# Will this change to a Trainium2 kernel pass its check?

The kernel runs 3 model parts in a row (whispe, codegen350, persimmon) on the 8 cores of one Trainium2 chip. It is written with Tile and Bass and kept as a source tree under src/, which a build step joins into one file. The check builds it, runs it in the instruction-level simulator with the race detector on, and compares the outputs with a reference. The source before the change passes.

## The change

~~~diff
--- a/src/codegen350/flow.py
+++ b/src/codegen350/flow.py
@@ -11,7 +11,7 @@
 from src.persimmon import enter as enter3
 from src.persimmon.merge import Merge
 from src.whispe import finish as finish1
-WEIGHTS = 25.0
+WEIGHTS = 23.5
 def run(kit):
     kit.arena.stage("codegen350.run")
     with Channel(kit, finish1.buffers(kit) + buffers(kit) + enter3.buffers(kit), 4) as channel:
@@ -29,14 +29,14 @@
     span = lambda j: (j * BLOCK, BLOCK)
     keys, first = qkv.Turned(kit, attend.SHAPE, qkv.K, 0, TOKENS), qkv.Turned(kit, attend.SHAPE, qkv.Q, *span(FIRST))
     last, values = qkv.Turned(kit, attend.SHAPE, qkv.Q, *span(LAST)), qkv.Values(kit, attend.SHAPE, qkv.V, 0, TOKENS)
-    out += [gate] + keys.ops(0, turn.puts) + first.ops(1, turn.puts) + values.ops(4, turn.puts) + last.ops(20, turn.puts)
+    out += [gate] + keys.ops(0, turn.puts) + first.ops(1, turn.puts) + values.ops(4, turn.puts) + last.ops(20, turn.puts, 0.3)
     one, zero = attend.block(kit, FIRST), attend.block(kit, LAST)
     ups = [Up(kit, FIRST), Up(kit, LAST)]
     downs = [Down(kit, j, channel) for j in (FIRST, LAST)]
     enter = enter3.Enter(kit, channel)
     out += one.ops(2, [values.last], keys.puts + first.puts)
     out += ups[0].ops(9, 0.0, None, one.exps, turn.puts)
-    out += downs[0].ops(11, 0.0, ups[0].gelus + [one.last])
+    out += downs[0].ops(11, 0.0, ups[0].gelus[:1] + [one.last])
     out += enter.ops(12, downs[0].sent)
     out += zero.ops(20, [values.last], keys.puts + last.puts, ups[0].gelus)
     out += ups[1].ops(24, 0.1, ups[0], zero.exps, ())
--- a/src/codegen350/qkv.py
+++ b/src/codegen350/qkv.py
@@ -3,6 +3,7 @@
 from src.common.planner import ACT, DVE, PE, Op, act, dve, pe
 from src.common.softmax import ROWS
 Q, K, V = range(3)
+PER = 2
 class Projection:
     def __init__(self, kit, shape, i, first, n):
         self.kit, self.shape, self.i, self.n = kit, shape, i, n
@@ -10,13 +11,18 @@
     def weight(self, k):
         at = (self.i * KT + k) * P
         return self.kit.stream.get("codegen350.qkvo")[:, at : at + P]
-    def matmuls(self):
-        self.ps = self.kit.ps("codegen350.scores", self.shape.scores, (P, self.n))
-        for k in range(KT):
+    def matmuls(self, part):
+        if part == 0:
+            self.ps = self.kit.ps("codegen350.scores", self.shape.scores, (P, self.n))
+        for k in range(part * PER, (part + 1) * PER):
             rhs = self.kit.live.h[:, k, self.span]
             self.kit.nc.tensor.matmul(self.ps[:], lhsT=self.weight(k), rhs=rhs, start=k == 0, stop=k == KT - 1)
-    def op(self, rank, needs):
-        return Op(PE, pe(*[self.n] * KT), self.matmuls, list(needs), rank, pool="scores")
+    def parts(self, rank, needs, patience):
+        out = []
+        for part in range(KT // PER):
+            after = out[-1:] + needs[part * PER : (part + 1) * PER]
+            out.append(Op(PE, pe(*[self.n] * PER), lambda part=part: self.matmuls(part), after, rank, patience, None if part else "scores"))
+        return out
 class Turned(Projection):
     def angles(self):
         kit = self.kit
@@ -32,24 +38,26 @@
         (lo, hi), live = ROWS[h], self.kit.live
         out = (live.q if self.i == Q else live.k)[h][lo:hi, self.span]
         (self.kit.nc.vector.tensor_copy if h else self.kit.nc.scalar.copy)(out, self.out[lo:hi, :])
-    def ops(self, rank, needs):
-        mm = self.op(rank, needs)
-        by = Op(DVE, dve(self.n, 2), self.angles, [mm], rank, frees=[mm])
+    def ops(self, rank, needs, patience=0.0):
+        mm = self.parts(rank, needs, patience)
+        by = Op(DVE, dve(self.n, 2), self.angles, mm[-1:], rank, frees=mm[:1])
         add = Op(PE, pe(self.n, self.n), self.add, [by], rank, pool="keys")
         self.puts = [Op(DVE if h else ACT, dve(self.n) if h else act(self.n), lambda h=h: self.put(h), [add], rank, frees=[add]) for h in range(2)]
-        return [mm, by, add] + self.puts
+        return [*mm, by, add] + self.puts
 class Values(Projection):
-    def matmuls(self):
-        self.ps = self.kit.ps("codegen350.scores", self.shape.scores, (P, TILES, 2, HEAD))
-        for t in range(TILES):
-            for k in range(KT):
-                lhs = self.kit.live.h[:, k, t * P : (t + 1) * P]
-                self.kit.nc.tensor.matmul(self.ps[:, t], lhsT=lhs, rhs=self.weight(k), start=k == 0, stop=k == KT - 1)
+    def matmuls(self, t):
+        if t == 0:
+            self.ps = self.kit.ps("codegen350.scores", self.shape.scores, (P, TILES, 2, HEAD))
+        for k in range(KT):
+            lhs = self.kit.live.h[:, k, t * P : (t + 1) * P]
+            self.kit.nc.tensor.matmul(self.ps[:, t], lhsT=lhs, rhs=self.weight(k), start=k == 0, stop=k == KT - 1)
     def put(self):
         out, src = self.kit.live.v[:].rearrange("p t h e -> p (t h) e"), self.ps[:].rearrange("p t h e -> p (t h) e")
         self.kit.nc.vector.tensor_copy(out[:, :, :HEAD], src)
     def ops(self, rank, needs):
-        mm = Op(PE, pe(*[P] * (KT * TILES)), self.matmuls, list(needs), rank, pool="scores")
-        self.last = Op(DVE, dve(TOKENS), self.put, [mm], rank, frees=[mm])
-        return [mm, self.last]
+        mm = []
+        for t in range(TILES):
+            mm.append(Op(PE, pe(*[P] * KT), lambda t=t: self.matmuls(t), mm[-1:] + list(needs), rank, 0.0, None if t else "scores"))
+        self.last = Op(DVE, dve(TOKENS), self.put, mm[-1:], rank, frees=mm[:1])
+        return mm + [self.last]
 
--- a/src/common/norms.py
+++ b/src/common/norms.py
@@ -7,9 +7,13 @@
         self.raw, self.mv = kit.sb(name + ".raw"), kit.sb(name + ".mv")
         self.mean, self.var, self.eps, self.neg, self.rstd, self.shift = (self.mv[lo:hi, i : i + 1] for i in range(6))
     def stats(self, parts):
+        for c, part in enumerate(parts):
+            self.part(c, part)
+        self.whole()
+    def part(self, c, x):
+        self.kit.nc.vector.bn_stats(self.raw[self.lo : self.hi, c, :], x)
+    def whole(self):
         nc, rows = self.kit.nc, slice(self.lo, self.hi)
-        for c, part in enumerate(parts):
-            nc.vector.bn_stats(self.raw[rows, c, :], part)
         nc.vector.bn_aggr(self.mv[rows, 0:2], self.raw[rows])
         nc.vector.tensor_scalar(self.eps, self.var, EPS, None, ALU.add)
     def total(self, x, junk):
--- a/src/persimmon/enter.py
+++ b/src/persimmon/enter.py
@@ -25,13 +25,14 @@
         norm, n = self.norm, self.n
         self.kit.live.sum = {}
         totals = self.totals = [Op(PE, pe(*[COLS] * 3), lambda i=i: finish2.run(self.kit, FIRST, i, RINGS[i]), [got], rank, pool=POOLS[i]) for i in range(2)]
-        stats = Op(DVE, 1.5, lambda: norm.stats([self.part(0), self.part(1)]), totals, rank)
-        root = Op(POOL, 0.75, norm.root, [stats], rank)
+        stats = [Op(DVE, 0.65, lambda i=i: norm.part(i, self.part(i)), [totals[i]], rank) for i in range(2)]
+        stats.append(Op(DVE, 0.35, norm.whole, list(stats), rank))
+        root = Op(POOL, 0.75, norm.root, stats[-1:], rank)
         centers = [Op(DVE, dve(COLS), lambda: norm.center(n[LO:HI, :COLS], self.part(0)), [root], rank)]
         centers.append(Op(ACT, act(COLS), lambda: norm.center_act(n[LO:HI, COLS:], self.part(1)), [root], rank))
         self.sent = Op(NET, net(0.5), self.send, centers, rank)
         keeps = [Op(DVE if i else ACT, dve(COLS) if i else act(COLS), lambda i=i: finish2.keep(self.kit, FIRST, i), centers, rank + 1, frees=[totals[i]]) for i in range(2)]
-        return [*totals, stats, root, *centers, self.sent, *keeps, Op(POOL, 1.1, self.double, keeps, rank + 5)]
+        return [*totals, *stats, root, *centers, self.sent, *keeps, Op(POOL, 1.1, self.double, keeps, rank + 5)]
 def turn(kit):
     nc, live = kit.nc, kit.live
     live.ng = kit.sb("persimmon.h")
--- a/src/persimmon/merge.py
+++ b/src/persimmon/merge.py
@@ -28,8 +28,8 @@
     def ops(self, rank, ready, needs):
         out, tens = [], []
         for k in range(KT):
-            a = Op(ACT, act(HIDDEN), lambda k=k: self.scale(k), [], rank, 0.3, ready=ready + k)
-            out += [a, Op(DVE, 1.35, lambda k=k: self.add(k), [a], rank, 0.3)]
+            a = Op(ACT, act(HIDDEN), lambda k=k: self.scale(k), [], rank, 0.4, ready=ready + k)
+            out += [a, Op(DVE, 1.35, lambda k=k: self.add(k), [a], rank, 0.4)]
         for m in range(HT):
             tens.append(Op(PE, 0.45, lambda m=m: self.products(m), list(needs) + tens[-1:], rank, 0.3, ready=ready + KT))
         return out + tens + [Op(DVE, 0.15, self.bias, list(tens), rank)]
--- a/src/whispe/begin.py
+++ b/src/whispe/begin.py
@@ -26,10 +26,10 @@
     for j in range(BLOCKS):
         block = norm_a.Block(kit, j)
         ops += block.ops(ops[:1])
-        q, k, v = qkv.block(kit, j, block.puts)
-        ops += q + k + v
-        queries.append(q[1:])
-        keys += k[1:]
+        mine, q, k, v = qkv.block(kit, j, block.puts)
+        ops += mine
+        queries.append(q)
+        keys += k
         values += v
         roots = block.roots
     ones = Op(POOL, 1.6, lambda: softmax.ones(kit, kit.nc.gpsimd.memset), list(roots), 25)
--- a/src/whispe/qkv.py
+++ b/src/whispe/qkv.py
@@ -3,18 +3,20 @@
 from src.common.softmax import ROWS
 from src.whispe.attend import SHAPE
 Q, K, V = range(3)
+ORDER = ((0, 4, 1, 5), (2, 6, 3, 7))
 class Projection:
     def __init__(self, kit, i, at, n):
         self.kit, self.i, self.span = kit, i, slice(at, at + n)
         self.t = at // P
-    def matmuls(self):
+    def matmuls(self, parts):
         nc, h, w = self.kit.nc, self.kit.live.h, self.kit.stream.get("whispe.qkv")
         n = self.span.stop - self.span.start
-        self.ps = self.kit.ps("whispe.scores", SHAPE.scores, (P, 2, HEAD) if self.i == V else (P, n))
-        for k in range(KT):
+        if 0 in parts:
+            self.ps = self.kit.ps("whispe.scores", SHAPE.scores, (P, 2, HEAD) if self.i == V else (P, n))
+        for k in (k for part in parts for k in ORDER[part]):
             weight, tokens = w[:, (self.i * KT + k) * P : (self.i * KT + k + 1) * P], h[:, k, self.span]
             lhs, rhs = (tokens, weight) if self.i == V else (weight, tokens)
-            nc.tensor.matmul(self.ps[:], lhsT=lhs, rhs=rhs, start=k == 0, stop=k == KT - 1)
+            nc.tensor.matmul(self.ps[:], lhsT=lhs, rhs=rhs, start=k == ORDER[0][0], stop=k == ORDER[1][-1])
     def put(self, h):
         nc, live, (lo, hi) = self.kit.nc, self.kit.live, ROWS[h]
         dst, bias = (live.q, "whispe_b_q") if self.i == Q else (live.k, "whispe_b_k")
@@ -28,12 +30,17 @@
         self.kit.nc.vector.tensor_tensor(self.kit.live.v[:, self.t, :, :HEAD], self.ps[:], bias, ALU.add)
     def ops(self, needs, rank):
         n = self.span.stop - self.span.start
-        mm = Op(PE, pe(*[n] * KT), self.matmuls, needs, rank, pool="scores")
         if self.i == V:
-            return [mm, Op(DVE, dve(P), self.put_values, [mm], rank, frees=[mm])]
-        return [mm] + [Op(DVE if h else ACT, dve(n) if h else act(n), lambda h=h: self.put(h), [mm], rank, frees=[mm]) for h in range(2)]
+            mm = Op(PE, pe(*[n] * KT), lambda: self.matmuls((0, 1)), needs, rank, pool="scores")
+            self.puts = [Op(DVE, dve(P), self.put_values, [mm], rank, frees=[mm])]
+            return [mm] + self.puts
+        a = Op(PE, pe(*[n] * (KT // 2)), lambda: self.matmuls((0,)), [needs[k] for k in ORDER[0]], rank, pool="scores")
+        b = Op(PE, pe(*[n] * (KT // 2)), lambda: self.matmuls((1,)), [a] + [needs[k] for k in ORDER[1]], rank)
+        self.puts = [Op(DVE if h else ACT, dve(n) if h else act(n), lambda h=h: self.put(h), [b], rank, frees=[a]) for h in range(2)]
+        return [a, b] + self.puts
 def block(kit, j, needs):
-    q, k = (Projection(kit, i, j * BLOCK, BLOCK).ops(needs, 2 * j + 2) for i in (Q, K))
-    v = [op for t in range(BLOCK // P) for op in Projection(kit, V, j * BLOCK + t * P, P).ops(needs, 11)]
-    return q, k, v
+    parts = [Projection(kit, i, j * BLOCK, BLOCK) for i in (Q, K)]
+    parts += [Projection(kit, V, j * BLOCK + t * P, P) for t in range(BLOCK // P)]
+    ops = [op for p in parts for op in p.ops(needs, 11 if p.i == V else 2 * j + 2)]
+    return ops, parts[0].puts, parts[1].puts, [op for p in parts[2:] for op in p.puts]
 
~~~

## Review

Nothing has been printed yet beyond the diff. Its hunk in src/codegen350/flow.py cuts the needs of downs[0] from all ups[0].gelus to the first one. The question for this read of flow.py: which ops are built, in which order and with which needs, and from where Up and Down are imported?

~~~text
$ cat -n src/codegen350/flow.py | sed -n '1,60p'
1	from src.codegen350 import attend, qkv
2	from src.codegen350.down import Down, buffers
3	from src.codegen350.config import TOKENS
4	from src.codegen350.enter import Turn
5	from src.codegen350.flow_dims import FIRST, LAST
6	from src.codegen350.up import Up
7	from src.common import planner
8	from src.common.dims import BLOCK
9	from src.common.exchange import Channel
10	from src.common.planner import SP, Op
11	from src.persimmon import enter as enter3
12	from src.persimmon.merge import Merge
13	from src.whispe import finish as finish1
14	WEIGHTS = 25.0
15	def run(kit):
16	    kit.arena.stage("codegen350.run")
17	    with Channel(kit, finish1.buffers(kit) + buffers(kit) + enter3.buffers(kit), 4) as channel:
18	        planner.emit(ops(kit, channel), {**attend.SHAPE.pools()})
19	def ops(kit, channel):
20	    live = kit.live
21	    live.hid, live.mix = kit.sb("codegen350.hid"), kit.sb("codegen350.mix")
22	    turn = Turn(kit)
23	    out = turn.ops(0)
24	    def behind():
25	        kit.stream.pump(4, gate=live.gate2)
26	        finish1.send(kit, channel, live.gate2)
27	        finish1.store(kit)
28	    gate = Op(SP, 0.0, behind, out[:1])
29	    span = lambda j: (j * BLOCK, BLOCK)
30	    keys, first = qkv.Turned(kit, attend.SHAPE, qkv.K, 0, TOKENS), qkv.Turned(kit, attend.SHAPE, qkv.Q, *span(FIRST))
31	    last, values = qkv.Turned(kit, attend.SHAPE, qkv.Q, *span(LAST)), qkv.Values(kit, attend.SHAPE, qkv.V, 0, TOKENS)
32	    out += [gate] + keys.ops(0, turn.puts) + first.ops(1, turn.puts) + values.ops(4, turn.puts) + last.ops(20, turn.puts)
33	    one, zero = attend.block(kit, FIRST), attend.block(kit, LAST)
34	    ups = [Up(kit, FIRST), Up(kit, LAST)]
35	    downs = [Down(kit, j, channel) for j in (FIRST, LAST)]
36	    enter = enter3.Enter(kit, channel)
37	    out += one.ops(2, [values.last], keys.puts + first.puts)
38	    out += ups[0].ops(9, 0.0, None, one.exps, turn.puts)
39	    out += downs[0].ops(11, 0.0, ups[0].gelus + [one.last])
40	    out += enter.ops(12, downs[0].sent)
41	    out += zero.ops(20, [values.last], keys.puts + last.puts, ups[0].gelus)
42	    out += ups[1].ops(24, 0.1, ups[0], zero.exps, ())
43	    out += downs[1].ops(26, 0.1, ups[1].gelus + [zero.last])
44	    out.append(Op(SP, 0.0, lambda: kit.stream.pump(4, gate=live.gate3), enter.totals))
45	    out += Merge(kit).ops(18, WEIGHTS, [enter.sent])
46	    return out
~~~

Lines 2 and 6 of flow.py import Down from src/codegen350/down.py and Up from src/codegen350/up.py; line 39 passes ups[0].gelus plus one.last as needs, all of which become the first gelu plus one.last. The question for down.py: how does Down.ops spread these needs over its matmuls, and which tile do they read?

~~~text
$ cat -n src/codegen350/down.py | sed -n '1,60p'
1	from src.codegen350.attend import POOLS, RINGS
2	from src.codegen350.config import BLOCKS, HT
3	from src.common.dims import COLS, KT, P, WIDTH
4	from src.common.planner import ACT, DVE, NET, PE, Op, act, dve, net, pe
5	def buffers(kit):
6	    kit.live.got = [kit.sb("codegen350.got") for _ in range(BLOCKS)]
7	    return [t[:] for t in kit.live.got]
8	class Down:
9	    def __init__(self, kit, j, channel):
10	        self.kit, self.j, self.channel, self.ps = kit, j, channel, {}
11	        self.part = kit.sb("codegen350.part")
12	    def matmuls(self, t, n):
13	        kit, live = self.kit, self.kit.live
14	        w_o = kit.stream.get("codegen350.qkvo")[:, 3 * KT * P : 4 * KT * P]
15	        down = kit.stream.get("codegen350.down").rearrange("p (k c) -> p k c", c=WIDTH)
16	        rows, cols = slice(t * P, (t + 1) * P), slice(n * COLS, (n + 1) * COLS)
17	        ps = self.ps[t, n] = kit.ps(*RINGS[n], (P, COLS))
18	        for m in range(HT):
19	            kit.nc.tensor.matmul(ps[:], lhsT=live.hid[:, m, self.j, rows], rhs=down[:, m, cols], start=m == 0, stop=False)
20	        kit.nc.tensor.matmul(ps[:], lhsT=live.mix[:, self.j, rows], rhs=w_o[:, cols], start=False, stop=True)
21	    def put(self, t, n):
22	        out = self.part[:, t, n * COLS : (n + 1) * COLS]
23	        (self.kit.nc.scalar.copy if n else self.kit.nc.vector.tensor_copy)(out, self.ps[t, n][:])
24	    def send(self):
25	        self.channel.swap(self.kit.live.got[self.j][:], self.part[:], "R (S p) t c -> S (R p) t c")
26	    def ops(self, rank, patience, needs):
27	        out, puts = [], []
28	        for t in range(2):
29	            for n in range(WIDTH // COLS):
30	                mm = Op(PE, pe(*[COLS] * (HT + 1)), lambda t=t, n=n: self.matmuls(t, n), list(needs), rank, patience, POOLS[n])
31	                puts.append(Op(ACT if n else DVE, act(COLS) if n else dve(COLS), lambda t=t, n=n: self.put(t, n), [mm], rank, frees=[mm]))
32	                out.append(mm)
33	        self.sent = Op(NET, net(1.0), self.send, list(puts), rank)
34	        return out + puts + [self.sent]
~~~

In down.py lines 18-20 each matmul op reads live.hid at every m in range(HT), plus live.mix, while line 30 takes the needs as given. Hazards: a hid read before its gelu wrote it; an engine queue that blocks. The question, from ups[0].gelus in flow.py: how many gelus does Up build, what does each write, and in which order are they chained?

~~~text
$ cat -n src/codegen350/up.py | sed -n '1,50p'
1	from src.codegen350.config import HIDDEN, HT
2	from src.common.dims import ACTF, BLOCK, KT, P
3	from src.common.planner import ACT, PE, TABLE, Op, act, pe
4	BANKS = (6, 7)
5	class Up:
6	    def __init__(self, kit, j):
7	        self.kit, self.j, self.ps = kit, j, {}
8	    def matmuls(self, m, part):
9	        kit, b = self.kit, m // 2
10	        w = kit.stream.get("codegen350.up").rearrange("p (k c) -> p k c", c=HIDDEN)
11	        if m % 2 == part == 0:
12	            self.ps[b] = kit.ps("codegen350.up", [BANKS[b]], (P, 2, BLOCK))
13	        for k in range(part * KT // 2, (part + 1) * KT // 2):
14	            rhs = kit.live.h[:, k, self.j * BLOCK : (self.j + 1) * BLOCK]
15	            kit.nc.tensor.matmul(self.ps[b][:, m % 2, :], lhsT=w[:, k, m * P : (m + 1) * P], rhs=rhs, start=k == 0, stop=k == KT - 1)
16	    def gelu(self, m):
17	        out, bias = self.kit.live.hid[:, m, self.j, :], self.kit.vecs.col("codegen350_b_up", m)
18	        self.kit.nc.scalar.activation(out, self.ps[m // 2][:, m % 2, :], ACTF.Gelu_apprx_tanh, bias=bias)
19	    def ops(self, rank, patience, before, exps, needs):
20	        out, self.gelus = [], []
21	        for m in range(HT):
22	            for part in range(2):
23	                after = out[-1:] + list(needs) + (before.gelus[m // 2 * 2 : m // 2 * 2 + 2] if before else [])
24	                out.append(Op(PE, pe(*[BLOCK] * (KT // 2)), lambda m=m, part=part: self.matmuls(m, part), after, rank, patience))
25	        for m, mm in enumerate(out[1::2]):
26	            cost = act(BLOCK) + (TABLE if exps and m == 0 else 0.0)
27	            self.gelus.append(Op(ACT, cost, lambda m=m: self.gelu(m), [mm] + list(exps) + self.gelus[-1:], rank + 1))
28	        return out + self.gelus
~~~

In up.py lines 25-27 each gelu m in range(HT) writes live.hid[:, m, j] on ACT and waits for its own matmul and the previous gelu, so the first gelu covers m=0 alone. Both files import Op from src/common/planner.py. The question there: how does emit order ops, by needs alone or also by estimated times, rank and patience?

~~~text
$ cat -n src/common/planner.py | sed -n '1,80p'
1	from collections import defaultdict
2	from dataclasses import dataclass, field
3	PE, ACT, DVE, POOL, SP, NET = "PE", "ACT", "DVE", "POOL", "SP", "NET"
4	HOP = 0.08
5	TABLE = 1.3
6	def pe(*columns):
7	    return sum(n / 1950 + 0.01 for n in columns)
8	def act(n, count=1):
9	    return count * (0.2 + n * 0.00083)
10	def dve(n, count=1):
11	    return count * (0.08 + n * 0.00104)
12	def net(megabytes):
13	    return 3.5 + 3 * megabytes
14	@dataclass(eq=False)
15	class Op:
16	    engine: str
17	    cost: float
18	    emit: object
19	    after: list = field(default_factory=list)
20	    rank: float = 0.0
21	    patience: float = 0.0
22	    pool: str = None
23	    frees: list = field(default_factory=list)
24	    ready: float = 0.0
25	def order(ops, pools):
26	    end, busy, takes, freed_by = {}, defaultdict(float), defaultdict(list), {}
27	    for op in ops:
28	        for taker in op.frees:
29	            freed_by[taker] = op
30	    left, out = list(ops), []
31	    def start(op):
32	        if any(a not in end for a in op.after):
33	            return None
34	        at = max([busy[op.engine], op.ready] + [end[a] + (HOP if a.engine != op.engine else 0.0) for a in op.after])
35	        if op.pool and len(takes[op.pool]) >= pools[op.pool]:
36	            last = freed_by[takes[op.pool][-pools[op.pool]]]
37	            if last not in end:
38	                return None
39	            at = max(at, end[last] + HOP)
40	        return at
41	    while left:
42	        starts = [(at + op.patience, op.rank, at, i) for i, op in enumerate(left) if (at := start(op)) is not None]
43	        assert starts, "the stage's work waits for itself"
44	        _, _, at, i = min(starts)
45	        op = left.pop(i)
46	        end[op] = busy[op.engine] = at + op.cost
47	        if op.pool:
48	            takes[op.pool].append(op)
49	        out.append((at, op))
50	    out.sort(key=lambda x: x[0])
51	    return out, max(end.values())
52	def emit(ops, pools):
53	    ordered, length = order(ops, pools)
54	    for _, op in ordered:
55	        op.emit()
56	    print("PLAN", len(ops), round(length, 1), [round(at, 1) for at, op in ordered if op.engine == NET])
57	    return length
~~~

In planner.py lines 50-55 ops are emitted sorted by modelled start, so an op without a need may be emitted ahead of the writer. The question, from attend.block and one.last in flow.py: which lines define block, last, exps, SHAPE and the pools?

~~~text
$ grep -rnE 'self\.(last|exps)\b|^def block|class Shape|class Block|^SHAPE|^POOLS|^RINGS|def pools|^(HT|KT|P|BLOCK|BLOCKS|HIDDEN|TOKENS|TILES|COLS|WIDTH|HEAD|FIRST|LAST)\b.*=|^FIRST, LAST|^class .*Attend|^class .*Attention' src
src/schedule.py:12:FIRST, LAST = STAGES[0], STAGES[-1]
src/common/dims.py:2:P = 128
src/common/dims.py:5:BLOCK = 256
src/common/dims.py:8:WIDTH = 1024
src/common/dims.py:9:KT = WIDTH // P
src/common/dims.py:10:HEAD = 64
src/common/dims.py:11:COLS = 512
src/common/heads.py:8:class Shape:
src/common/heads.py:24:    def pools(self):
src/common/heads.py:93:class Block:
src/common/heads.py:111:        self.exps = []
src/common/heads.py:118:            self.exps += ex
src/common/heads.py:125:            self.last = Op(NET, 0.0, lambda: self.send(self.j, self.rows), [div], rank + 1)
src/common/heads.py:126:            return out + [div, self.last]
src/common/heads.py:128:        self.last = Op(ACT, act(BLOCK), lambda: self.put(self.j, self.turned), [turn], rank + 1, frees=[turn])
src/common/heads.py:129:        return out + [div, turn, self.last]
src/whispe/config.py:3:TOKENS = 768
src/whispe/config.py:4:BLOCKS = TOKENS // BLOCK
src/whispe/config.py:6:TILES = TOKENS // P
src/whispe/config.py:7:HIDDEN = 4096
src/whispe/norm_a.py:8:FIRST, NEXT = 3.4, 0.9
src/whispe/norm_a.py:40:class Block:
src/whispe/attend.py:4:SHAPE = heads.Shape("whispe", TOKENS, False, SCALE, scores=(0, 1, 2, 3), keys=(4, 5), mixed=6, row=7)
src/whispe/qkv.py:35:def block(kit, j, needs):
src/persimmon/config.py:4:HIDDEN = 1024
src/persimmon/config.py:5:HT = HIDDEN // P
src/codegen350/config.py:3:TOKENS = 512
src/codegen350/config.py:4:BLOCKS = TOKENS // BLOCK
src/codegen350/config.py:6:TILES = TOKENS // P
src/codegen350/config.py:7:HIDDEN = 512
src/codegen350/config.py:8:HT = HIDDEN // P
src/codegen350/flow_dims.py:1:FIRST, LAST = 1, 0
src/codegen350/attend.py:3:SHAPE = heads.Shape("codegen350", TOKENS, True, SCALE, scores=(0, 1), keys=(2, 3), mixed=4, row=5)
src/codegen350/attend.py:4:RINGS = (("codegen350.scores", SHAPE.scores), ("codegen350.keys", SHAPE.keys))
src/codegen350/attend.py:5:POOLS = ("scores", "keys")
src/codegen350/attend.py:6:def block(kit, j):
src/codegen350/qkv.py:53:        self.last = Op(DVE, dve(TOKENS), self.put, [mm], rank, frees=[mm])
src/codegen350/qkv.py:54:        return [mm, self.last]
~~~

src/common/heads.py holds Shape at line 8 and Block at 93, with exps at 111-118 and last at 125-129; HT is 512 // 128 = 4 from src/codegen350/config.py lines 7-8, so gelus 1 to 3 lost their edge. The question for heads.py lines 72-132: which ops and costs lie between the last exp and last, and on which engines?

~~~text
$ cat -n src/common/heads.py | sed -n '72,132p'
72	                exp(kit, p[:, i, i * P :], ps[:, i, i * P :], a.scale)
73	        else:
74	            exp(kit, p[:], ps[:], a.scale)
75	    def sums(self, block):
76	        a, h = self.a, self.h
77	        for i in range(STEPS):
78	            n = a.seen(STEPS * self.j + i) // P
79	            for t in range(n):
80	                lhs, rhs = self.tiles[t // 2][:, t % 2, i * P : (i + 1) * P], self.kit.live.v[:, t, h, : HEAD + 1]
81	                self.kit.nc.tensor.matmul(block.mixed[:, i, h, : HEAD + 1], lhsT=lhs, rhs=rhs, start=t == 0, stop=t == n - 1)
82	    def ops(self, rank, needs):
83	        cols = [sum(n for _, _, n in c) for c in self.chunks]
84	        score = [Op(PE, pe(n), lambda c=c: self.score(c), list(needs), rank, pool="scores") for c, n in enumerate(cols)]
85	        top = [Op(DVE, dve(n), lambda c=c: self.max(c), [score[c]], rank, frees=[score[c]]) for c, n in enumerate(cols)]
86	        if len(self.part) > 1:
87	            top.append(Op(DVE, 0.15, self.combine, list(top), rank))
88	        row = Op(PE, pe(P, P), self.row, list(top), rank, pool="row")
89	        copy = Op(ACT, act(BLOCK), self.copy, [row], rank, frees=[row])
90	        keys = [Op(PE, pe(BLOCK, BLOCK), lambda p=p: self.keys(p), [copy], rank, pool="keys") for p in range(self.pairs)]
91	        ex = [Op(ACT, act(2 * BLOCK), lambda p=p: self.exp(p), [keys[p]], rank, frees=[keys[p]]) for p in range(self.pairs)]
92	        return score + top + [row, copy] + keys + ex, ex
93	class Block:
94	    def __init__(self, kit, a, j, send=None, put=None):
95	        self.kit, self.a, self.j, self.send, self.put = kit, a, j, send, put
96	        self.units = [Unit(kit, a, j, h) for h in range(2)]
97	    def open(self):
98	        self.mixed, self.rows = self.kit.ps(self.a.name + ".mixed", [self.a.mixed], (P, STEPS, 2, PITCH)), self.kit.sb(self.a.name + ".rows")
99	        self.units[0].sums(self)
100	    def divide(self):
101	        groups = lambda ap: ap.rearrange("p i h e -> p (i h) e")
102	        mixed = self.mixed[:]
103	        out = self.rows[:].rearrange("p i (h e) -> p (i h) e", h=2)
104	        divide(self.kit, out, groups(mixed[:, :, :, :HEAD]), groups(mixed[:, :, :, HEAD : HEAD + 1]), self.kit.sb(self.a.name + ".rec"))
105	    def turn(self):
106	        self.turned = self.kit.ps(self.a.name + ".keys", self.a.keys, (P, STEPS, P), dtype=BF16)
107	        for i in range(STEPS):
108	            self.kit.nc.tensor.transpose(self.turned[:, i, :], self.rows[:, i, :], self.kit.consts.eye)
109	    def ops(self, rank, values=(), queries=(), table=()):
110	        out, sums = [], []
111	        self.exps = []
112	        for h, u in enumerate(self.units):
113	            mine, ex = u.ops(rank + h, queries)
114	            if table and h == 0:
115	                ex[0].cost += TABLE
116	            for op in ex:
117	                op.after += list(table)
118	            self.exps += ex
119	            n = sum(self.a.seen(STEPS * self.j + i) // P for i in range(STEPS))
120	            first = [sums[0]] if h else []
121	            sums.append(Op(PE, n * 0.035, (lambda: self.units[1].sums(self)) if h else self.open, ex + list(values) + first, rank + h, pool=None if h else "mixed"))
122	            out += mine + [sums[-1]]
123	        div = Op(DVE, 0.6, self.divide, list(sums), rank + 1, frees=[sums[0]])
124	        if self.send:
125	            self.last = Op(NET, 0.0, lambda: self.send(self.j, self.rows), [div], rank + 1)
126	            return out + [div, self.last]
127	        turn = Op(PE, pe(P, P), self.turn, [div], rank + 1, pool="keys")
128	        self.last = Op(ACT, act(BLOCK), lambda: self.put(self.j, self.turned), [turn], rank + 1, frees=[turn])
129	        return out + [div, turn, self.last]
~~~

No PLAN line has been printed so far, so the times are taken from the source. Two other hazards stand: Merge may start 1.5 earlier in the model than before (WEIGHTS 23.5), perhaps ahead of its weights, and split needs may index puts wrongly. The question: which lines pump or get weights, and which build puts?

~~~text
$ grep -rnE 'stream\.(get|pump|drop|free)|puts (\+)?=|puts\.append|HT \+|live\.gate[0-9]? =|"(codegen350|persimmon|whispe)\.(hid|mix|qkvo|up|down)"' src
src/whispe/flow.py:22:    kit.stream.pump(9)
src/whispe/flow.py:30:        kit.stream.pump(3)
src/whispe/norm_a.py:59:        self.puts = [Op(DVE if k // 4 else ACT, dve(BLOCK) if k // 4 else act(BLOCK), lambda k=k: self.put(k), flips + needs, PER * self.j + 1) for k in range(KT)]
src/whispe/plan.py:22:    Buf("whispe.mix", (P, KT, ROWS), BF16, OUT, OUT),
src/whispe/plan.py:30:    Buf("whispe.hid", (P, 4, ROWS), BF16, FFN, FFN, 3),
src/whispe/begin.py:12:    kit.stream.pump(1)
src/whispe/begin.py:15:    kit.stream.pump(2)
src/whispe/begin.py:19:    kit.stream.pump(2)
src/whispe/begin.py:21:    kit.stream.pump(AHEAD - 4)
src/whispe/ffn.py:8:    w = kit.stream.get(f"whispe.up{c}").rearrange("p (k c) -> p k c", c=CHUNK)
src/whispe/ffn.py:9:    ps, hid = kit.ps("whispe.up", UP, (P, PER, ROWS)), kit.sb("whispe.hid")
src/whispe/ffn.py:18:    w = kit.stream.get(f"whispe.down{c}").rearrange("p (k c) -> p k c", c=WIDTH)
src/whispe/ffn.py:26:    live.down = [kit.ps("whispe.down", [b], (ROWS, COLS)) for b in DOWN]
src/whispe/out_proj.py:29:    mix = kit.sb("whispe.mix")
src/whispe/out_proj.py:35:            w = kit.stream.get(f"whispe.o{k // (KT // 2)}").rearrange("p (k c) -> p k c", c=WIDTH)
src/whispe/qkv.py:11:        nc, h, w = self.kit.nc, self.kit.live.h, self.kit.stream.get("whispe.qkv")
src/persimmon/down.py:7:    w = kit.stream.get(f"persimmon.down{n}").rearrange("p (k c) -> p k c", c=COLS)
src/persimmon/down.py:9:        ps = kit.ps("persimmon.down", BANKS, (P, COLS))
src/persimmon/config.py:14:    return out + [Load(f"persimmon.down{n}", "persimmon.down", [down[:, :, n * COLS : (n + 1) * COLS]]) for n in range(IN // COLS)]
src/persimmon/flow.py:13:    kit.arena.stage("persimmon.up")
src/persimmon/flow.py:22:        kit.arena.stage("persimmon.down")
src/persimmon/merge.py:7:    slot = kit.stream.get(f"persimmon.up{k // PAIR}").rearrange("p (k c) -> p k c", c=HIDDEN)
src/persimmon/plan.py:4:STAGES = ["persimmon.up", "persimmon.down"]
src/persimmon/plan.py:17:    Buf("persimmon.hid", (P, HT, BLOCK), BF16, UP, DOWN),
src/persimmon/up.py:6:        live.hid3 = kit.sb("persimmon.hid")
src/persimmon/up.py:7:    ps = kit.ps("persimmon.up", BANKS, (P, BLOCK))
src/codegen350/down.py:14:        w_o = kit.stream.get("codegen350.qkvo")[:, 3 * KT * P : 4 * KT * P]
src/codegen350/down.py:15:        down = kit.stream.get("codegen350.down").rearrange("p (k c) -> p k c", c=WIDTH)
src/codegen350/down.py:27:        out, puts = [], []
src/codegen350/down.py:30:                mm = Op(PE, pe(*[COLS] * (HT + 1)), lambda t=t, n=n: self.matmuls(t, n), list(needs), rank, patience, POOLS[n])
src/codegen350/down.py:31:                puts.append(Op(ACT if n else DVE, act(COLS) if n else dve(COLS), lambda t=t, n=n: self.put(t, n), [mm], rank, frees=[mm]))
src/codegen350/config.py:16:        Load("codegen350.qkvo", "codegen350.run", [k_tiles("w_q"), k_tiles("w_k"), k_tiles("w_v"), k_tiles("w_o")]),
src/codegen350/config.py:17:        Load("codegen350.up", "codegen350.run", [k_tiles("w_up")]),
src/codegen350/config.py:18:        Load("codegen350.down", "codegen350.run", [k_tiles("w_down")]),
src/codegen350/flow.py:21:    live.hid, live.mix = kit.sb("codegen350.hid"), kit.sb("codegen350.mix")
src/codegen350/flow.py:25:        kit.stream.pump(4, gate=live.gate2)
src/codegen350/flow.py:44:    out.append(Op(SP, 0.0, lambda: kit.stream.pump(4, gate=live.gate3), enter.totals))
src/codegen350/plan.py:27:    Buf("codegen350.mix", (P, BLOCKS, BLOCK), BF16, RUN, RUN),
src/codegen350/plan.py:28:    Buf("codegen350.hid", (P, HT, BLOCKS, BLOCK), BF16, RUN, RUN),
src/codegen350/enter.py:32:                    kit.live.gate2 = mm
(47 lines in all)
~~~

The list names src/whispe/norm_a.py line 59, where puts follow k in range(KT), which fits needs[k] in whispe, and src/persimmon/merge.py line 7 for the Merge weights; it was cut at 40 of 47. The question for src/codegen350/enter.py, from gate2 there and Turn in flow.py: does puts[k] write h[:, k]?

~~~text
$ cat -n src/codegen350/enter.py | sed -n '1,60p'
1	from src.codegen350.attend import POOLS, RINGS
2	from src.codegen350.config import ROWS, TILES, TOKENS
3	from src.common.dims import ACTF, ALU, BF16, COLS, HALF, KT, P
4	from src.common.norms import Norm
5	from src.common.planner import ACT, DVE, PE, Op, act, dve, pe
6	from src.whispe import finish as finish1
7	PAIRS = KT // 2
8	def buffers(kit):
9	    kit.live.rows2 = kit.sb("codegen350.all")
10	    return [kit.live.rows2[:]]
11	def run(kit, channel):
12	    live = kit.live
13	    parts = [ps[:ROWS, :] for ps in live.down]
14	    norm, n = Norm(kit, "codegen350.ln", 0, ROWS), kit.sb("codegen350.n")
15	    norm.stats(parts)
16	    norm.root()
17	    norm.center(n[:, :COLS], parts[0])
18	    norm.center_act(n[:, COLS:], parts[1])
19	    channel.gather(live.rows2[:], n[:], "R (b i) c -> S (R i) b c", i=HALF)
20	    finish1.run(kit)
21	class Turn:
22	    def __init__(self, kit):
23	        self.kit, self.ps = kit, {}
24	        self.h = kit.live.h = kit.sb("codegen350.h")
25	    def flip(self, b):
26	        kit = self.kit
27	        self.ps[b] = kit.ps(*RINGS[b % 2], (P, 2, TOKENS), dtype=BF16)
28	        for k in (2 * b, 2 * b + 1):
29	            for t in range(TILES):
30	                mm = kit.nc.tensor.transpose(self.ps[b][:, k % 2, t * P : (t + 1) * P], kit.live.rows2[:, t, k * P : (k + 1) * P], kit.consts.eye)
31	                if k == t == 0:
32	                    kit.live.gate2 = mm
33	    def put(self, k):
34	        nc, src, vec = self.kit.nc, self.ps[k // 2][:, k % 2, :], self.kit.vecs
35	        g, b = vec.col("codegen350_g_a", k), vec.col("codegen350_b_a", k)
36	        if k % 2:
37	            nc.scalar.activation(self.h[:, k, :], src, ACTF.Identity, bias=b, scale=g)
38	        else:
39	            nc.vector.tensor_scalar(self.h[:, k, :], src, g, b, ALU.mult, ALU.add)
40	    def ops(self, rank):
41	        out, self.puts = [], []
42	        for b in range(PAIRS):
43	            flip = Op(PE, pe(*[P] * (2 * TILES)), lambda b=b: self.flip(b), [], rank, pool=POOLS[b % 2])
44	            out.append(flip)
45	            for k in (2 * b, 2 * b + 1):
46	                cost = act(TOKENS) if k % 2 else dve(TOKENS)
47	                self.puts.append(Op(ACT if k % 2 else DVE, cost, lambda k=k: self.put(k), [flip], rank, frees=[flip]))
48	        return out + self.puts
~~~

Lines 28-47 of enter.py show put(k) writing h[:, k] with puts in k order, so that hazard closes. Open: planner.py emits by start, so a Down matmul may precede gelu 2 or 3 that writes live.hid. The question for lib/concourse: what do Tile and the simulator do with a read of a tile part that nothing has written?

~~~text
$ grep -rnE '(uninit|unwritten|never written|not written|without.*writ|read before|stale|before.*writ)' lib/concourse
(library or docs, not printed)
~~~

The grep pointed to timeline_sim.py line 176, where the field check_uninitialized_reads of CoreConfig defaults to True; it did not show what Tile itself does when building such a read. The question for lib/concourse: which lines of the interpreter or of tile files act on check_uninitialized_reads or refuse a read with no writer?

~~~text
$ grep -rnE 'check_uninitialized|[Uu]ninitiali[sz]ed (read|mem|SBUF|tile)|no (prior )?(writer|producer)|(read|reads) .{0,30}(no write|has no|never|nothing)' lib/concourse
(library or docs, not printed)
~~~

The lines show the flag defaulting to true in bass_interp_rust.pyi at 453 and 1131, and none of them shows a refusal at build. The question, from kit.sb("codegen350.hid") in flow.py and Buf in the plan: which lines place such tiles, clear them or add edges when memory is taken over?

~~~text
$ grep -rnE 'def (sb|ps|stage|place|take|open|close|release)\b|tile_pool|\.tile\(|memset|add_dep|tile_wait|class (Arena|Kit|Buf)\b' src
src/common/kit.py:4:class Kit:
src/common/kit.py:10:    def sb(self, name):
src/common/kit.py:12:    def ps(self, name, banks, shape, **kw):
src/common/arena.py:6:class Buf:
src/common/arena.py:36:class Arena:
src/common/arena.py:45:    def open(self, stack):
src/common/arena.py:49:    def stage(self, name):
src/common/arena.py:52:    def take(self, name):
src/common/arena.py:56:        return self.sbuf.tile(list(b.shape), b.dtype, name=f"{name}_{n}".replace(".", "_"), offset=self.offsets[name, n % b.count])
src/common/arena.py:59:        return self.psum.tile(list(shape), dtype, name=f"{name}_{n}".replace(".", "_"), offset=index * BANK)
src/common/consts.py:48:        nc.vector.memset(self.ones[:], 1.0)
src/common/consts.py:49:        nc.vector.memset(self.power[:], -0.5)
src/common/softmax.py:15:def operands(kit, name, memset):
src/common/softmax.py:21:        memset(t[0][HEAD:P, :], 0.0)
src/common/softmax.py:22:        memset(t[1][0:HEAD, :], 0.0)
src/common/softmax.py:23:def ones(kit, memset):
src/common/softmax.py:25:        memset(kit.live.k[h][at : at + 1, :], 1.0)
src/common/softmax.py:26:    memset(kit.live.v[:, :, :, HEAD : HEAD + 1], 1.0)
src/common/heads.py:97:    def open(self):
src/whispe/flow.py:26:    softmax.operands(kit, "codegen350", kit.nc.gpsimd.memset)
src/whispe/flow.py:27:    softmax.ones(kit, kit.nc.gpsimd.memset)
src/whispe/begin.py:23:    softmax.operands(kit, "whispe", kit.nc.vector.memset)
src/whispe/begin.py:35:    ones = Op(POOL, 1.6, lambda: softmax.ones(kit, kit.nc.gpsimd.memset), list(roots), 25)
src/whispe/out_proj.py:13:    kit.nc.vector.memset(live.y1[0:OWN, WIDTH:], 0.0)
src/persimmon/flow.py:38:def close(kit, n, channel):
src/build.py:181:    def place(name):
~~~

The grep shows tiles placed by offset at src/common/arena.py line 56; none of the matched memsets names live.hid, and no added edge is in the list. The question for arena.py: does taking codegen350.hid give a fresh tile at an offset that other buffers may have used, with no writer to order an early read against gelu?

~~~text
$ cat -n src/common/arena.py | sed -n '1,62p'
1	from dataclasses import dataclass
2	from math import prod
3	from src.common.dims import BANK, BF16, F32
4	LIMIT = 207 * 1024
5	@dataclass(frozen=True)
6	class Buf:
7	    name: str
8	    shape: tuple
9	    dtype: object
10	    first: str
11	    last: str
12	    count: int = 1
13	    @property
14	    def bytes(self):
15	        size = prod(self.shape[1:]) * (2 if self.dtype is BF16 else 4)
16	        return -(-size // 32) * 32
17	def plan(bufs, stages):
18	    at = {s: i for i, s in enumerate(stages)}
19	    slots = [(b, i) for b in bufs for i in range(b.count)]
20	    slots.sort(key=lambda x: (-(at[x[0].last] - at[x[0].first] + 1) * x[0].bytes, x[0].name, x[1]))
21	    placed, out = [], {}
22	    for b, i in slots:
23	        lo, hi = at[b.first], at[b.last]
24	        assert lo <= hi, b
25	        taken = sorted((o, o + n) for o, n, l, h in placed if l <= hi and lo <= h)
26	        off = 0
27	        for s, e in taken:
28	            if off + b.bytes <= s:
29	                break
30	            off = max(off, e)
31	        placed.append((off, b.bytes, lo, hi))
32	        out[b.name, i] = off
33	    top = max(o + n for o, n, _, _ in placed)
34	    assert top <= LIMIT, f"the plan needs {top} bytes per partition"
35	    return out
36	class Arena:
37	    def __init__(self, tc, bufs, stages):
38	        self.bufs = {b.name: b for b in bufs}
39	        assert len(self.bufs) == len(bufs)
40	        self.offsets = plan(bufs, stages)
41	        self.at = {s: i for i, s in enumerate(stages)}
42	        self.now = 0
43	        self.turn = {}
44	        self.tc = tc
45	    def open(self, stack):
46	        self.sbuf = stack.enter_context(self.tc.sbuf_pool(name="arena", bufs=1))
47	        self.psum = stack.enter_context(self.tc.psum_pool(name="banks", bufs=1))
48	        return self
49	    def stage(self, name):
50	        assert self.at[name] >= self.now
51	        self.now = self.at[name]
52	    def take(self, name):
53	        b = self.bufs[name]
54	        assert self.at[b.first] <= self.now <= self.at[b.last], f"{name} is not planned for stage {self.now}"
55	        n = self.turn[name] = self.turn.get(name, -1) + 1
56	        return self.sbuf.tile(list(b.shape), b.dtype, name=f"{name}_{n}".replace(".", "_"), offset=self.offsets[name, n % b.count])
57	    def bank(self, name, index, shape, dtype=F32):
58	        n = self.turn[name] = self.turn.get(name, -1) + 1
59	        return self.psum.tile(list(shape), dtype, name=f"{name}_{n}".replace(".", "_"), offset=index * BANK)
60	    def turn_of(self, name, banks, shape, dtype=F32):
61	        n = self.turn.get(name, -1) + 1
62	        return self.bank(name, banks[n % len(banks)], shape, dtype)
~~~

arena.py lines 52-56 give a fresh tile at an offset that plan (lines 24-32) may reuse from stages that do not overlap; no line there clears it or adds an edge. Hazard of live.hid stays open and likely fires; norm_a.py line 59 and enter.py line 47 close the puts order. Question for the check: does a Down matmul read hid parts before their gelu?

## Verdict

1. flow.py line 39 gave downs[0] all ups[0].gelus and one.last; the change leaves gelu 0 and one.last.
2. down.py lines 18-19 read live.hid at m = 0..3 (HT = 512 // 128 = 4). up.py lines 25-27 write each m in its own chained ACT op.
3. planner.py lines 50-55 emit by modelled start, so without a need on its writer a reader may be emitted first.
4. Let E be the end of the last exp. Gelu 0 costs 0.4125 + 1.3 and ends at E+1.71. The path sums, div, turn (heads.py 121-128) takes about 0.08+0.245+0.08+0.6+0.08+0.151+0.08 = 1.316, so last is ready before gelu 0 ends. Its lower rank (3 against 10) likely puts it ahead of gelu 1, ending at E+2.125. Down may start at E+2.205, while gelus 2 and 3 start at E+2.54 and E+2.95. A delay of last by one gelu still leaves gelu 3 late.
5. The early read then has no writer in program order: the tile is fresh at a planned offset (arena.py 52-56). The later gelu is likely ordered after that read, so likely no race; the flag check_uninitialized_reads defaults to true in bass_interp_rust.pyi (453, 1131).
6. Put order: norm_a.py 59 and enter.py 47 keep k order, closed. Merge's earlier time, the PE pool competition and the channel stay open, weighed lower.

Forecast: bad read.

## The check

~~~text
tile_stack_whispe_codegen350_persimmon.py: 45 modules, 1537 lines
E   concourse.bass_interp.WorkerFailure: Worker process crashed during simulation: 1 (exit code 1), 2 (exit code 1), 3 (exit code 1), 4 (exit code 1), 5 (exit code 1), 6 (exit code 1), 7 (exit code 1), 8 (exit code 1)
E   Worker 1 raised RuntimeError: Attempt to read data for sbuf tensor codegen350_hid_0_1475 (id: 152) accessed memory that's potentially conflicting with
E     - whispe_n_5_297 (debug: Some(OpDebugInfo(OpDebugInfoData { op_name: None, tensorizer_id: None, filename: Some("tile_stack_whispe_codegen350_persimmon.py"), lineno: Some(78), bass_funcname: Some("common_arena__Arena.take"), kernel_name: Some("test_tile_stack_whispe_codegen350_persimmon:timed_kernel"), 
E    [len(self.mem_ids) = 216]
E   caused by RuntimeError: in instruction I-3855: OpDebugInfo(OpDebugInfoData { op_name: None, tensorizer_id: None, filename: Some("tile_stack_whispe_codegen350_persimmon.py"), lineno: Some(420), bass_funcname: Some("codegen350_down__Down.matmuls"), kernel_name: Some("test_tile_stack_whispe_codegen350_persimmon:timed_kernel"), 
E   (The other workers' errors are in this exception's `raised`, and on stderr.)
1 failed
~~~

## Finding the cause

The check answered yes: Down.matmuls read codegen350_hid_0 where bytes were last written through whispe_n_5. The message does not show which m the instruction I-3855 read. The question for check.log: do the lines naming I-3855, PLAN or codegen350_hid give its offset?

~~~text
$ grep -rnE 'PLAN|I-3855|codegen350_hid|uninitialized' check.log
21:RuntimeError: in instruction I-3855: OpDebugInfo(OpDebugInfoData { op_name: None, tensorizer_id: None, filename: Some("tile_stack_whispe_codegen350_persimmon.py"), lineno: Some(420), bass_funcname: Some("codegen350_down__Down.matmuls"), kernel_name: Some("test_tile_stack_whispe_cod
37:RuntimeError: Attempt to read data for sbuf tensor codegen350_hid_0_1475 (id: 152) accessed memory that's potentially conflicting with
41:RuntimeError: in instruction I-3855: OpDebugInfo(OpDebugInfoData { op_name: None, tensorizer_id: None, filename: Some("tile_stack_whispe_codegen350_persimmon.py"), lineno: Some(420), bass_funcname: Some("codegen350_down__Down.matmuls"), kernel_name: Some("test_tile_stack_whispe_cod
57:RuntimeError: Attempt to read data for sbuf tensor codegen350_hid_0_1475 (id: 152) accessed memory that's potentially conflicting with
61:RuntimeError: in instruction I-3855: OpDebugInfo(OpDebugInfoData { op_name: None, tensorizer_id: None, filename: Some("tile_stack_whispe_codegen350_persimmon.py"), lineno: Some(420), bass_funcname: Some("codegen350_down__Down.matmuls"), kernel_name: Some("test_tile_stack_whispe_cod
77:RuntimeError: Attempt to read data for sbuf tensor codegen350_hid_0_1475 (id: 152) accessed memory that's potentially conflicting with
81:RuntimeError: in instruction I-3855: OpDebugInfo(OpDebugInfoData { op_name: None, tensorizer_id: None, filename: Some("tile_stack_whispe_codegen350_persimmon.py"), lineno: Some(420), bass_funcname: Some("codegen350_down__Down.matmuls"), kernel_name: Some("test_tile_stack_whispe_cod
97:RuntimeError: Attempt to read data for sbuf tensor codegen350_hid_0_1475 (id: 152) accessed memory that's potentially conflicting with
101:RuntimeError: in instruction I-3855: OpDebugInfo(OpDebugInfoData { op_name: None, tensorizer_id: None, filename: Some("tile_stack_whispe_codegen350_persimmon.py"), lineno: Some(420), bass_funcname: Some("codegen350_down__Down.matmuls"), kernel_name: Some("test_tile_stack_whispe_co
117:RuntimeError: Attempt to read data for sbuf tensor codegen350_hid_0_1475 (id: 152) accessed memory that's potentially conflicting with
121:RuntimeError: in instruction I-3855: OpDebugInfo(OpDebugInfoData { op_name: None, tensorizer_id: None, filename: Some("tile_stack_whispe_codegen350_persimmon.py"), lineno: Some(420), bass_funcname: Some("codegen350_down__Down.matmuls"), kernel_name: Some("test_tile_stack_whispe_co
137:RuntimeError: Attempt to read data for sbuf tensor codegen350_hid_0_1475 (id: 152) accessed memory that's potentially conflicting with
[cut]
~~~

The lines give no m and no offset for I-3855; they show that the repeated RuntimeErrors name codegen350_hid_0_1475, with line 420 in Down.matmuls. The patch requires the last gelu of ups[0], which is chained behind the others. The question: does the check pass with that need restored?

The message names a read of codegen350_hid_0_1475 by Down.matmuls in bytes last written through whispe_n_5_297. down.py lines 18-19 read live.hid for m = 0 to 3, and up.py lines 25-27 fill each m by one ACT gelu, each waiting for the one before. The change cut line 39 of flow.py from ups[0].gelus to ups[0].gelus[:1], so the Down op needed gelu 0 and one.last alone. planner.py lines 50-55 emit ops by modelled start, and one.last, of lower rank, likely took ACT ahead of the remaining gelus. A Down matmul was then emitted before the gelu that writes its part of hid, with no writer to wait for, and met bytes left by whispe.n. Needing gelus[-1:] covers all four through their chain.

~~~diff
--- a/src/codegen350/flow.py
+++ b/src/codegen350/flow.py
@@ -36,7 +36,7 @@
     enter = enter3.Enter(kit, channel)
     out += one.ops(2, [values.last], keys.puts + first.puts)
     out += ups[0].ops(9, 0.0, None, one.exps, turn.puts)
-    out += downs[0].ops(11, 0.0, ups[0].gelus[:1] + [one.last])
+    out += downs[0].ops(11, 0.0, ups[0].gelus[-1:] + [one.last])
     out += enter.ops(12, downs[0].sent)
     out += zero.ops(20, [values.last], keys.puts + last.puts, ups[0].gelus)
     out += ups[1].ops(24, 0.1, ups[0], zero.exps, ())
~~~

The read of codegen350_hid by Down.matmuls should find all four parts written by their gelus, and the kernel likely passes. A remaining risk is the earlier Merge time of 23.5 and the reordered parts of the projections, whose pools and accumulation order were followed only in part.

~~~text
tile_stack_whispe_codegen350_persimmon.py: 45 modules, 1537 lines
Relative error of output 0 in the simulator: 3.339e-03
Relative error of output 1 in the simulator: 4.811e-03
Relative error of output 2 in the simulator: 5.610e-03
1 passed
~~~

## Why

In src/codegen350/down.py, lines 18-19, each Down matmul op reads live.hid at every m, and HT is 4, while up.py lines 25-27 fill one m per gelu, each later gelu needing the one before. The change cut the gelu needs of downs[0] in flow.py from all four to the first. Because planner.py lines 50-55 emit by modelled start, a Down op could precede a later gelu. The check stopped in Down.matmuls, on a read of codegen350_hid_0 potentially conflicting with whispe_n_5. Replacing gelus[:1] by gelus[-1:], with the rest of the change kept, passed. The runs do not show which m was read early.

In these versions, the first Down block failed when it needed gelu 0 and one.last, and held when it needed one.last and the chain's last gelu, with or without the earlier gelus.

Read before the verdict: src/codegen350/flow.py:1-60, src/codegen350/down.py:1-60, src/codegen350/up.py:1-50, src/common/planner.py:1-80, src/common/heads.py:72-132, src/codegen350/enter.py:1-60, src/common/arena.py:1-62.
